# Will this change to a Trainium2 kernel pass its check?

The kernel runs 3 model parts in a row (retnet, hunyuan, clip) on the 8 cores of one Trainium2 chip. It is written with Tile and Bass and kept as a source tree under src/, which a build step joins into one file. The check builds it, runs it in the instruction-level simulator with the race detector on, and compares the outputs with a reference. The source before the change passes.

## The change

~~~diff
--- a/src/clip/config.py
+++ b/src/clip/config.py
@@ -54,7 +54,7 @@
     return [(at, min(size, count - at)) for at in range(0, count, size)]
 SCRATCH = {
     "probs": ("scores", 320, 7), "smask": ("scores", 640, 4), "rowmax": ("scores", 8, 8), "pt": ("scores", 512, 2),
-    "up_z": ("up", 512, 2), "tanh": ("up", 512, 2),
+    "up_z": ("up", 512, 2), "tanh": ("tanh", 512, 2),
     "ln_x": ("norm", 160, 2), "ln_c": ("norm", 320, 2), "ln_sq": ("norm", 160, 2), "ln_cg": ("norm", 320, 2),
     **{name: ("norm", 32, 2) for name in ("ln_var", "rs_y", "rs_r", "rs_p")},
     "fn_stats": ("io", 24, 2), **{name: ("io", 8, 2) for name in ("fn_mv", "fn_var", "fn_y", "fn_r", "fn_p")},
--- a/src/clip/loads.py
+++ b/src/clip/loads.py
@@ -26,7 +26,7 @@
     plan = [Group("gains", Load(raw, *gains)), Group("vec1", load_vectors(k, 1))]
     for name in ("w_k", "w_v", "w_q"):
         w = weight_tile(k, name, 0)
-        plan.append(Group(name, Load(w, (w[:, :, 0:QKV], k.ins[name][0].rearrange("(p m) f -> p m f", m=MT)))))
+        plan.append(Group(name, Load(w, (w[:, :, 0:QKV], k.ins[name][0].rearrange("(p m) f -> p m f", m=MT)), short=True)))
     return [*plan, Group("masks", load_masks(k)), Group("vec0", load_vectors(k, 0)), Group("vec2", load_vectors(k, 2))]
 def load_vectors(k, table):
     ins = k.ins
--- a/src/common/memory_map.py
+++ b/src/common/memory_map.py
@@ -59,7 +59,8 @@
     ("h.ffn_in",    21024, "h.cross", "h.ffn",   "high"),
     ("h.x2tok",      2112, "h.cross", "h.last"),
     ("h.gate",       5632, "h.cross", "h.ffn"),
-    ("h.wdn",       16896, "h.ffn",   "h.down"),
+    ("h.wdn",       12288, "h.cross", "h.down"),
+    ("h.wdn_rest",   4608, "h.cross", "h.down"),
     ("h.hid",        9216, "h.ffn",   "h.down"),
     ("h.ffn",       18560, "h.ffn",   "h.ffn",   "high"),
     ("h.sums_in",   16896, "h.ffn",   "h.last"),
@@ -81,7 +82,8 @@
     ("c.normed",     7680, "h.down",  "c.main",  "high"),
     ("c.wup_rest",  12800, "c.main",  "c.end"),
     ("c.wdown",     25600, "c.main",  "c.end"),
-    ("c.up",         8192, "c.main",  "c.end"),
+    ("c.up",         4096, "c.main",  "c.end"),
+    ("c.tanh",       4096, "c.main",  "c.end"),
     ("c.yall",      15360, "c.end",   "c.end"),
 )
 BANKS = {
--- a/src/hunyuan/layer.py
+++ b/src/hunyuan/layer.py
@@ -10,7 +10,7 @@
 from src.hunyuan.config import AHEAD, E, H, HALF, KT, M_TXT, NT, OWN, SL, T
 from src.hunyuan.cross import alloc_cross, centre, spread
 from src.hunyuan.ffn import alloc_down, alloc_ffn, fold_scale, fold_shift, residual_base, up_first
-from src.hunyuan.loads import first_plan, load_fourth, load_qkv, load_wco, load_wo_wcq
+from src.hunyuan.loads import first_plan, load_qkv, load_wco, load_wo_wcq
 from src.hunyuan.mod import finish_mod345, gate_rows, own_gate, split_gate
 from src.hunyuan.oproj import alloc_proj
 from src.hunyuan.plan import (
@@ -78,7 +78,7 @@
     L.block.share("c1", L.cAll[1][:], L.cT[:, 1, :, :], read="read")
 def feed_forward(L):
     enter(L, "ffn")
-    load_fourth(L)
+    L.stream.hold(L.rall[:])
     L.nc.scalar.preload_act_table(ACT.Gelu_apprx_tanh)
     alloc_ffn(L)
     finish_mod345(L, 0, 1)
--- a/src/hunyuan/loads.py
+++ b/src/hunyuan/loads.py
@@ -67,11 +67,11 @@
     L.wm345, upper, lower = plan_wmod(L, 33 * 128, 33 * 128, "wm345")
     L.wup = Tiled(lambda k: tile(L, "wup", "w_up", [128, k, HID], BF), KT, 3)
     w_up = L.wup.loads(L.ins["w_up"].rearrange("(t p) n -> p t n", p=128))
-    load_later(L, [*L.co_rest, *upper, *lower, *w_up], L.Vall[:])
-def load_fourth(L):
     src = L.ins["w_down"].rearrange("(t p) n -> p t n", p=128)
-    L.wdn = [tile(L, "wdn", "w_down", [128, HT, c1 - c0], BF) for c0, c1 in DOWN_COLS]
-    load_later(L, [Load(t, (t[:], src[:, :, c0:c1])) for t, (c0, c1) in zip(L.wdn, DOWN_COLS)], L.rall[:])
+    rooms = ("wdn", "wdn", "wdn_rest")
+    L.wdn = [tile(L, room, "w_down", [128, HT, c1 - c0], BF) for room, (c0, c1) in zip(rooms, DOWN_COLS)]
+    w_down = [Load(t, (t[:], src[:, :, c0:c1])) for t, (c0, c1) in zip(L.wdn, DOWN_COLS)]
+    load_later(L, [*L.co_rest, *upper, *lower, *w_up, *w_down], L.Vall[:])
 def load_later(L, loads, after=None):
     if after is not None:
         L.stream.hold(after)
--- a/src/hunyuan/plan.py
+++ b/src/hunyuan/plan.py
@@ -31,7 +31,7 @@
 ORDER_CROSS = """
 q0 cob q1 n0 q2 n1 s0 q3 n2 s1 t0 load s2 v0 n3 t1 s3 v1 t2 w22 m0 v2 t3 c0 v3 m1 share3 c1 m2 w14 c2
 """
-ORDER_UP = "d0 d1 u0 f0 u1 u2 f11 u3 u4 u5"
+ORDER_UP = "d0 d1 u0 u1 u2 f0 u3 u4 f11 u5"
 ORDER_DOWN = "d2 f2 d3 f3 d4 f4 d5 f5"
 RANK_DOWN = {2: -2, 3: -2, 4: 4, 5: 5}
 LAST_PRODUCT = "d5"
~~~

## Review

The diff splits h.wdn into two rooms that now open in h.cross, splits c.up, and moves the w_down loads into the third plan. This look at src/common/memory_map.py asks which other rooms live from h.cross to h.down and how the table's spans and the "high" mark are written.

~~~text
$ cat -n src/common/memory_map.py | sed -n '30,108p'
30	    ("h.wo",        30976, "r.down",  "h.proj"),
31	    ("h.text",       9728, "r.ffn",   "h.proj"),
32	    ("r.rows",      26880, "r.ffn",   "h.attn"),
33	    ("r.sum",        4096, "r.ffn",   "r.last"),
34	    ("h.keep",       4800, "r.out",   "h.last",  "high"),
35	    ("h.wm2",        5632, "r.ffn",   "h.qkv"),
36	    ("h.early",      7744, "r.out",   "h.qkv",   "high"),
37	    ("h.wm01",      11264, "r.out",   "r.out",   "high"),
38	    ("h.wqkv",      11616, "r.ffn",   "h.qkv",   "high"),
39	    ("h.mod",        1056, "r.out",   "h.proj",  "high"),
40	    ("h.heads",      8288, "r.down",  "h.attn",  "high"),
41	    ("h.z",          7552, "r.last",  "h.proj",  "high"),
42	    ("h.xh",        12288, "r.ffn",   "h.qkv"),
43	    ("h.hT",        16896, "r.last",  "h.qkv"),
44	    ("h.text_in",   13888, "h.qkv",   "h.cross", "high"),
45	    ("h.mix_in",     5632, "h.qkv",   "h.proj"),
46	    ("h.own",        1760, "h.qkv",   "h.proj",  "high"),
47	    ("h.soft",       2432, "h.qkv",   "h.attn",  "high"),
48	    ("h.pt",        13824, "h.attn",  "h.attn",  "high"),
49	    ("h.wcq",       30976, "h.qkv",   "h.cross"),
50	    ("h.wco",       30976, "h.attn",  "h.cross"),
51	    ("h.memT",       4096, "h.attn",  "h.proj"),
52	    ("h.stream",    10560, "h.proj",  "h.ffn"),
53	    ("h.proj",       5184, "h.proj",  "h.proj",  "high"),
54	    ("h.wm345",     16896, "h.cross", "h.cross", "high"),
55	    ("h.wup",       16896, "h.cross", "h.ffn"),
56	    ("h.cross",     17984, "h.cross", "h.cross"),
57	    ("h.qc",         3072, "h.cross", "h.cross"),
58	    ("h.centred",    2496, "h.cross", "h.ffn"),
59	    ("h.ffn_in",    21024, "h.cross", "h.ffn",   "high"),
60	    ("h.x2tok",      2112, "h.cross", "h.last"),
61	    ("h.gate",       5632, "h.cross", "h.ffn"),
62	    ("h.wdn",       16896, "h.ffn",   "h.down"),
63	    ("h.hid",        9216, "h.ffn",   "h.down"),
64	    ("h.ffn",       18560, "h.ffn",   "h.ffn",   "high"),
65	    ("h.sums_in",   16896, "h.ffn",   "h.last"),
66	    ("h.rows",      11264, "h.ffn",   "h.last"),
67	    ("c.scores",    23552, "h.last",  "c.end"),
68	    ("c.wo",         7680, "h.last",  "c.end"),
69	    ("c.norm",       8704, "h.last",  "c.end"),
70	    ("c.wup",       12800, "h.last",  "c.end"),
71	    ("h.down",      10560, "h.down",  "h.last"),
72	    ("c.stream",    46080, "h.down",  "c.end",   "high"),
73	    ("c.heads",     14720, "h.down",  "c.end",   "high"),
74	    ("c.wk",         6400, "h.ffn",   "c.main"),
75	    ("c.wv",         6400, "h.ffn",   "c.main"),
76	    ("c.wq",         7680, "h.ffn",   "c.main"),
77	    ("h.rows_late",  5632, "h.ffn",   "c.main"),
78	    ("c.masks",      2560, "h.ffn",   "c.end",   "high"),
79	    ("c.io",         3264, "h.ffn",   "c.end",   "high"),
80	    ("c.vectors",     992, "h.down",  "c.end",   "high"),
81	    ("c.normed",     7680, "h.down",  "c.main",  "high"),
82	    ("c.wup_rest",  12800, "c.main",  "c.end"),
83	    ("c.wdown",     25600, "c.main",  "c.end"),
84	    ("c.up",         8192, "c.main",  "c.end"),
85	    ("c.yall",      15360, "c.end",   "c.end"),
86	)
87	BANKS = {
88	    "r.all": (0, 1, 2, 3, 4, 5, 6, 7), "r.sum": (7,),
89	    "h.turn": (0, 1, 2), "h.qk": (3, 4), "h.v": (5, 6), "h.tq": (7,), "h.bias": (6,), "h.heads": (7,), "h.mod": (7, 3),
90	    "h.early": (0, 1, 2, 3, 4, 5), "h.late": (0, 1, 2, 0, 1, 5), "h.max": (0, 1), "h.row": (7,), "h.exp": (2, 4),
91	    "h.pv": (6,),
92	    "h.memT": (0, 1), "h.kv": (4, 5), "h.gain": (6,), "h.vectors": (6,), "h.own": (1, 2), "h.mix": (3,),
93	    "h.out": (0, 1, 2),
94	    "h.cq": (0, 1), "h.css": (2,), "h.cs": (3, 4, 7, 3, 0, 1, 4, 7), "h.ct": (5,), "h.cv": (6,), "h.mix2": (2,),
95	    "h.co": (0, 1, 7), "h.mean": (3,), "h.var": (4,), "h.gate": (5, 6),
96	    "h.bup": (7,), "h.x2": (6, 7), "h.up": (0, 1, 2, 3, 4, 5), "h.first": (6, 7), "h.down": (3, 4), "h.sum": (7,),
97	    "c.mm": (0, 1, 2), "c.s": (3, 4), "c.t": (5, 6),
98	}
99	WARM_BANK = 7
~~~

The table at lines 44-66 shows h.text_in, h.wcq, h.wco, h.stream, h.wm345, h.wup, h.cross, h.qc, h.centred, h.ffn_in, h.x2tok and h.gate alive in h.cross beside the two new rooms. Which code places these rooms and holds a load back?

~~~text
$ grep -rnE 'memory_map|"high"\)? ?[=:]|def (hold|enter|tile|place|load_later|later|open|close|room|push|pump)\b|\.hold\(|rall\b|load_fourth|load_third|load_later' src
src/hunyuan/layer.py:13:from src.hunyuan.loads import first_plan, load_fourth, load_qkv, load_wco, load_wo_wcq
src/hunyuan/layer.py:65:    L.rall = tile(L, "ffn_in", "rall", [128, 8, OWN], F32)
src/hunyuan/layer.py:69:    L.block = open_block(L, [L.m345, *L.cAll, L.rall, L.x2tok], ["c0", "c0 rest", "c1", "scale", "x2", "m345", "read"])
src/hunyuan/layer.py:77:    L.block.share("scale", L.rall[:], L.rstd[:], read="read")
src/hunyuan/layer.py:81:    load_fourth(L)
src/hunyuan/plan.py:13:from src.hunyuan.loads import load_third
src/hunyuan/plan.py:73:    "load": load_third, "m": turn_mix2, "c": co_part,
src/hunyuan/ffn.py:57:    nc.vector.tensor_tensor(u[:], up[:], L.rall[:, :, HALF * hf:HALF * hf + HALF], ALU.mult)
src/hunyuan/loads.py:57:    load_later(L, [*plan_wqkv(L), *m2[0], *m2[1], *plan_text(L), *plan_late_vectors(L)])
src/hunyuan/loads.py:61:    load_later(L, [*plan_o, *plan_cq], L.x[NT - 1][:])
src/hunyuan/loads.py:65:    load_later(L, plan_co[:4])
src/hunyuan/loads.py:66:def load_third(L):
src/hunyuan/loads.py:70:    load_later(L, [*L.co_rest, *upper, *lower, *w_up], L.Vall[:])
src/hunyuan/loads.py:71:def load_fourth(L):
src/hunyuan/loads.py:74:    load_later(L, [Load(t, (t[:], src[:, :, c0:c1])) for t, (c0, c1) in zip(L.wdn, DOWN_COLS)], L.rall[:])
src/hunyuan/loads.py:75:def load_later(L, loads, after=None):
src/hunyuan/loads.py:77:        L.stream.hold(after)
src/common/arena.py:2:from src.common.memory_map import BANKS, ROOMS, SBUF_BYTES, STAGES
src/common/arena.py:18:        if side == "high":
src/common/arena.py:44:    def place(self, name, shape, dtype, offset):
src/common/arena.py:48:    def tile(self, name, shape, dtype, at=None):
src/common/arena.py:53:        def place(k, name, shape, dtype):
src/common/arena.py:61:def enter(L, stage):
src/common/arena.py:63:def tile(L, room, name, shape, dtype, at=None):
src/common/arena.py:79:    def enter(self, stage):
src/common/arena.py:85:    def place(self, name, shape, dtype, offset):
src/common/stream.py:84:    def hold(self, *aps):
src/common/exchange.py:11:    def open(self, landing, slots, stream=None, alternate=False):
src/common/exchange.py:22:    def close(self):
src/common/program.py:30:    def close(self):
src/common/program.py:40:    def room(self, name):
src/clip/layer.py:3:from src.common.memory_map import WARM_BANK
src/clip/layer.py:34:    def tile(self, name, shape, dtype, room):
src/build.py:181:    def place(name):
~~~

The result points to arena.py for placing and to stream.py line 84 for holding, and layer.py line 65 puts rall in ffn_in. This read of src/common/arena.py asks how rooms get their offsets, what the "high" side does, and how a tile is given its place in a room.

~~~text
$ cat -n src/common/arena.py | sed -n '1,80p'
1	from src.common.basics import BYTES, F32
2	from src.common.memory_map import BANKS, ROOMS, SBUF_BYTES, STAGES
3	GRAIN = 32
4	BANK_BYTES = 2048
5	def width(shape, dtype):
6	    size = BYTES[dtype]
7	    for n in shape[1:]:
8	        size *= n
9	    return -(-size // GRAIN) * GRAIN
10	def lay_out(rooms):
11	    when = {room[0]: tuple(STAGES.index(stage) for stage in room[2:4]) for room in rooms}
12	    assert len(when) == len(rooms), "two rooms of one name"
13	    places = {}
14	    for name, size, *_, side in (room if len(room) == 5 else (*room, "low") for room in rooms):
15	        born, dies = when[name]
16	        assert born <= dies and size % GRAIN == 0, name
17	        taken = [places[o] for o in places if when[o][0] <= dies and born <= when[o][1]]
18	        if side == "high":
19	            taken = [(SBUF_BYTES - first - other, other) for first, other in taken]
20	        at = 0
21	        for first, other in sorted(taken):
22	            if at + size <= first:
23	                break
24	            at = max(at, first + other)
25	        assert at + size <= SBUF_BYTES, f"no place for {name}: it would end at {at + size}"
26	        places[name] = (SBUF_BYTES - at - size if side == "high" else at), size
27	    return places
28	class Ring:
29	    def __init__(self, place, name, shape, dtype, n):
30	        self.place, self.name, self.shape, self.dtype, self.n, self.turn = place, name, shape, dtype, n, 0
31	    def next(self, shape=None, dtype=None):
32	        k, self.turn = self.turn % self.n, self.turn + 1
33	        return self.place(k, self.name, shape or self.shape, dtype or self.dtype)
34	class Room:
35	    def __init__(self, arena, name, stages, first, size):
36	        self.arena, self.name, self.stages, self.first, self.size = arena, name, stages, first, size
37	        self.used, self.end, self.turns = 0, 0, {}
38	    def take(self, size, at):
39	        if at is None:
40	            at, self.used = self.used, self.used + size
41	        self.end = max(self.end, at + size)
42	        assert self.end <= self.size, f"room {self.name} ends at {self.size}, not {self.end}"
43	        return self.first + at
44	    def place(self, name, shape, dtype, offset):
45	        born, dies = self.stages
46	        assert born <= self.arena.stage <= dies, f"{name} in {self.name}, which is not in use in {STAGES[self.arena.stage]}"
47	        return self.arena.place(name, shape, dtype, offset)
48	    def tile(self, name, shape, dtype, at=None):
49	        return self.place(name, shape, dtype, self.take(width(shape, dtype), at))
50	    def ring(self, name, shape, dtype, n, at=None):
51	        size = width(shape, dtype)
52	        first = self.take(n * size, at)
53	        def place(k, name, shape, dtype):
54	            assert width(shape, dtype) <= size, name
55	            return self.place(name, shape, dtype, first + k * size)
56	        return Ring(place, name, shape, dtype, n)
57	    def next(self, name, shape, dtype, n=2):
58	        if name not in self.turns:
59	            self.turns[name] = self.ring(name, shape, dtype, n)
60	        return self.turns[name].next(shape, dtype)
61	def enter(L, stage):
62	    L.arena.enter(f"{L.letter}.{stage}")
63	def tile(L, room, name, shape, dtype, at=None):
64	    return L.room(room).tile(name, shape, dtype, at)
65	def ring(L, room, name, shape, dtype, n, at=None):
66	    return L.room(room).ring(name, shape, dtype, n, at)
67	def scratch(L, room, name, shape, dtype=F32, n=2):
68	    return L.room(room).next(name, shape, dtype, n)
69	def bank(L, use, shape, dtype=F32):
70	    return L.arena.rings[f"{L.letter}.{use}"].next(shape, dtype)
71	class Arena:
72	    def __init__(self, tc, stack):
73	        self.sbuf = stack.enter_context(tc.sbuf_pool(name="arena", bufs=1))
74	        self.psum = stack.enter_context(tc.psum_pool(name="banks", bufs=1))
75	        self.serial, self.stage = 0, 0
76	        places, stages = lay_out(ROOMS), {room[0]: tuple(map(STAGES.index, room[2:4])) for room in ROOMS}
77	        self.rooms = {name: Room(self, name, stages[name], *places[name]) for name in places}
78	        self.rings = {use: self.bank_ring(use, banks) for use, banks in BANKS.items()}
79	    def enter(self, stage):
80	        assert STAGES.index(stage) >= self.stage, f"{stage} comes before {STAGES[self.stage]}"
~~~

The hold that feed_forward now calls by itself is defined in src/common/stream.py at line 84, as the grep showed. This read asks what later loads of the stream wait for.

~~~text
$ cat -n src/common/stream.py | sed -n '1,80p'
1	from contextlib import contextmanager
2	from src.common.order import after as wait_for
3	from src.common.order import seen_by
4	RING = 28
5	DMA = 16
6	SHORT = 352
7	def in_runs(out, src):
8	    n, every = out.shape[-1], slice(None)
9	    count = next(c for c in range(1, n + 1) if n % c == 0 and n // c <= SHORT)
10	    cols = [slice(i * n // count, (i + 1) * n // count) for i in range(count)]
11	    if len(out.shape) == 4:
12	        parts = [(every, every, i, c) for i in range(out.shape[2]) for c in cols]
13	    elif len(out.shape) == 3 and count == 1 and out.shape[1] * n > SHORT:
14	        parts = [(every, slice(i, None, 2)) for i in range(2)]
15	    else:
16	        parts = [(every,) * (len(out.shape) - 1) + (c,) for c in cols]
17	    return [(out[p], src[p]) for p in parts]
18	class Load:
19	    def __init__(self, tile, *parts, queue="sync", short=False):
20	        self.tile, self.queue = tile, queue
21	        self.parts = [piece for part in parts for piece in in_runs(*part)] if short else parts
22	class Group:
23	    def __init__(self, name, *loads, behind=None, marked=False):
24	        self.name, self.loads, self.behind, self.marked = name, loads, behind, marked
25	        self.count = DMA * sum(len(load.parts) for load in loads)
26	        self.by_pool = any(load.queue == "gpsimd" for load in loads)
27	class Tiled:
28	    def __init__(self, make, n, per):
29	        self.per = per
30	        self.chunks = [(k0, min(per, n - k0), make(min(per, n - k0))) for k0 in range(0, n, per)]
31	    def row(self, kt):
32	        return self.chunks[kt // self.per][2][:, kt % self.per]
33	    def loads(self, src, short=False):
34	        return [Load(t, (t[:], src[:, k0:k0 + k]), short=short) for k0, k, t in self.chunks]
35	class Table:
36	    def __init__(self, rows):
37	        self.rows, self.parts, self.at, self.used = rows, [], {}, 0
38	    def add(self, name, *vectors):
39	        self.at.setdefault(name, self.used)
40	        for src in vectors:
41	            n = src.shape[0] // 128
42	            self.parts.append((self.rows[self.used:self.used + n, :], src.rearrange("(m p) -> m p", p=128)))
43	            self.used += n
44	    def load(self):
45	        return Load(self.rows, *self.parts)
46	class Stream:
47	    def __init__(self, tc):
48	        self.tc, self.nc = tc, tc.nc
49	        self.ring = [tc.alloc_semaphore(f"load{i}") for i in range(RING)]
50	        self.turn, self.loads = 0, []
51	    def semaphore(self, group):
52	        if group.marked or group.by_pool:
53	            return self.tc.alloc_semaphore("load_" + group.name)
54	        self.turn += 1
55	        return self.ring[(self.turn - 1) % RING]
56	    @contextmanager
57	    def section(self, name, plan, done=None):
58	        assert sum(not (g.marked or g.by_pool) for g in plan) <= RING, "two groups in flight would share a semaphore"
59	        marks = {g.name: (self.semaphore(g), g.count) for g in plan}
60	        finished = [] if done is not None else plan
61	        done = {} if done is None else done
62	        done.update({marks[g.name]: [load.tile[:] for load in g.loads if g in finished] for g in plan if not g.marked})
63	        with self.nc.named_scope("load_" + name), self.tc.tile_critical(name=name, done=done):
64	            for e in plan:
65	                for load in e.loads:
66	                    queue = getattr(self.nc, load.queue)
67	                    if e.behind is not None:
68	                        queue.wait_ge(*marks[e.behind])
69	                    for out, src in load.parts:
70	                        queue.dma_start(out=out, in_=src).then_inc(marks[e.name][0], DMA)
71	            yield marks
72	    def wait(self, engine, mark, name):
73	        with self.tc.tile_critical(name=name, done={}):
74	            engine.wait_ge(*mark)
75	    def load(self, out, src, queue="sync", after=None, depth=None, reason="loads go between the exchanges"):
76	        dma = getattr(self.nc, queue).dma_start(out=out, in_=src)
77	        if depth is not None:
78	            if len(self.loads) >= depth:
79	                wait_for(self, dma, self.loads[-depth], "limit the loads in flight")
80	            self.loads.append(dma)
~~~

In arena.py lines 10-27 rooms are placed first-fit in table order, low or high, and line 25 stops the build when one does not fit; stream.py lines 75-80 order loads by depth where one is given, and the lines past 80 are unread. This read asks for SBUF_BYTES, STAGES and the earlier rooms, so offsets can be computed.

~~~text
$ cat -n src/common/memory_map.py | sed -n '1,31p'
1	STAGES = (
2	    "r.start", "r.attn", "r.out", "r.ffn", "r.down", "r.last",
3	    "h.qkv", "h.attn", "h.proj", "h.cross", "h.ffn", "h.down", "h.last",
4	    "c.main", "c.end",
5	)
6	SBUF_BYTES = 212832
7	ROOMS = (
8	    ("const",         544, "r.start", "c.end"),
9	    ("r.stats",       384, "r.start", "r.out"),
10	    ("r.xs",         3072, "r.start", "r.out"),
11	    ("r.x1",         6144, "r.attn",  "r.last"),
12	    ("r.x1r",        8256, "r.attn",  "r.out"),
13	    ("r.small",      2112, "r.start", "r.ffn"),
14	    ("r.sends",      5728, "r.attn",  "r.ffn"),
15	    ("r.wup",       16384, "r.attn",  "r.ffn"),
16	    ("r.wo",        16384, "r.attn",  "r.out"),
17	    ("r.mix",       49152, "r.start", "r.out"),
18	    ("r.xts",       24672, "r.start", "r.attn"),
19	    ("r.fade",       3072, "r.start", "r.attn"),
20	    ("r.proj",      56320, "r.start", "r.attn"),
21	    ("r.heads",     12288, "r.start", "r.attn"),
22	    ("r.cycle",      8192, "r.start", "r.attn"),
23	    ("r.wdn",       16384, "r.out",   "r.down"),
24	    ("r.recv",      24576, "r.out",   "r.last"),
25	    ("r.parts",     12288, "r.out",   "r.last"),
26	    ("r.x1r_late",  16512, "r.out",   "r.ffn"),
27	    ("r.hid",        8192, "r.out",   "r.down"),
28	    ("r.y",          3360, "r.ffn",   "h.qkv"),
29	    ("r.own_rows",   4096, "r.ffn",   "h.proj"),
30	    ("h.wo",        30976, "r.down",  "h.proj"),
31	    ("h.text",       9728, "r.ffn",   "h.proj"),
~~~

The stream.py lines printed so far end inside load, just before hold. This read of its last lines asks on which queue hold waits, for what, and how load orders itself after it; the moved w_down loads and the bare hold in feed_forward depend on that.

~~~text
$ cat -n src/common/stream.py | sed -n '75,120p'
75	    def load(self, out, src, queue="sync", after=None, depth=None, reason="loads go between the exchanges"):
76	        dma = getattr(self.nc, queue).dma_start(out=out, in_=src)
77	        if depth is not None:
78	            if len(self.loads) >= depth:
79	                wait_for(self, dma, self.loads[-depth], "limit the loads in flight")
80	            self.loads.append(dma)
81	        if after is not None:
82	            wait_for(self, dma, after, reason)
83	        return dma
84	    def hold(self, *aps):
85	        seen_by(self.nc.sync, *aps)
~~~

The hunk in src/hunyuan/loads.py moves the w_down loads to load_third behind L.Vall. This read asks what load_later does with queue and order, how the tiles are sized, and what is queued in the plans around it.

~~~text
$ cat -n src/hunyuan/loads.py | sed -n '1,80p'
1	from src.common.arena import tile
2	from src.common.basics import BF, row_of
3	from src.common.stream import Group, Load, Table, Tiled
4	from src.hunyuan.config import D, D_TXT, DOWN_COLS, E, HID, HT, KT, NT, SL
5	def plan_cond(L):
6	    L.cond = L.keep("cond", [1, SL], BF)
7	    return [Load(L.cond, (L.cond[:], L.ins["cond"][:, :]), queue="scalar")]
8	def plan_early_vectors(L):
9	    ins = L.ins
10	    L.bm01r = tile(L, "early", "bm01r", [1, 2 * D], BF)
11	    L.bqkvr = tile(L, "early", "bqkvr", [1, 3 * SL], BF)
12	    L.hrows = tile(L, "early", "hrows", [20, E], BF)
13	    biases = [(L.bqkvr[:, i * SL:(i + 1) * SL], row_of(ins[n])) for i, n in enumerate(("b_q", "b_k", "b_v"))]
14	    heads = [(L.hrows[i:i + 1, :], row_of(ins[n])) for i, n in enumerate(("g_qn", "g_kn", "g_cqn", "g_ckn"))]
15	    return [
16	        Load(L.bm01r, (L.bm01r[:], row_of(ins["b_mod"][0:2 * D])), queue="scalar"),
17	        Load(L.bqkvr, *biases, queue="scalar"),
18	        Load(L.hrows, *heads, (L.hrows[4:20, :], ins["b_cq"].rearrange("(h e) -> h e", e=E)), queue="scalar"),
19	    ]
20	def plan_late_vectors(L):
21	    ins = L.ins
22	    L.table = Table(L.keep("vrows", [83, 128], BF))
23	    L.table.add("b_mod", ins["b_mod"][2 * D:6 * D])
24	    for name in ("b_o", "b_co", "b_down", "b_up"):
25	        L.table.add(name, ins[name][:])
26	    L.bckv = L.keep("bckv", [128, 2 * SL], BF)
27	    every = [row_of(ins[n]).to_broadcast([128, SL]) for n in ("b_ck", "b_cv")]
28	    return [L.table.load(), Load(L.bckv, (L.bckv[:, 0:SL], every[0]), (L.bckv[:, SL:2 * SL], every[1]))]
29	def plan_wmod(L, c0, n, room, pieces=1, short=False):
30	    m, src = n // pieces, L.ins["w_mod"]
31	    tiles = [(tile(L, room, "wma", [128, m], BF), tile(L, room, "wmb", [48, m], BF)) for _ in range(pieces)]
32	    cols = [slice(c0 + i * m, c0 + i * m + m) for i in range(pieces)]
33	    upper = [Load(wa, (wa[:], src[0:128, c]), short=short) for (wa, _), c in zip(tiles, cols)]
34	    lower = [Load(wb, (wb[:], src[128:176, c]), short=short) for (_, wb), c in zip(tiles, cols)]
35	    return tiles, upper, lower
36	def plan_wqkv(L):
37	    L.wqkv = [tile(L, "wqkv", "wqkv", [128, KT, SL], BF) for _ in range(3)]
38	    sources = (L.ins[name].rearrange("(p t) n -> p t n", t=KT) for name in ("w_q", "w_k", "w_v"))
39	    return [Load(t, (t[:], src), short=True) for t, src in zip(L.wqkv, sources)]
40	def plan_text(L):
41	    L.memx = tile(L, "text", "memx", [128, 2, D_TXT], BF)
42	    L.wckv = tile(L, "text", "wckv", [128, 2, 8, SL], BF)
43	    weights = [(L.wckv[:, i, :, :], L.ins[n].rearrange("(p t) n -> p t n", t=8)) for i, n in enumerate(("w_ck", "w_cv"))]
44	    mem = L.ins["mem"].rearrange("(t p) n -> p t n", p=128)
45	    return [Load(L.memx, (L.memx[:], mem), short=True), Load(L.wckv, *weights, short=True)]
46	def plan_square(L, name, room, rows="(t p) n -> p t n", per=2, short=False):
47	    w = Tiled(lambda k: tile(L, room, name, [128, k, D], BF), KT, per)
48	    return w, w.loads(L.ins[name].rearrange(rows, p=128), short)
49	def first_plan(L):
50	    L.wm01, upper, lower = plan_wmod(L, 0, 22 * 128, "wm01", pieces=2, short=True)
51	    return [
52	        Group("cond", *plan_cond(L)), Group("early", *plan_early_vectors(L)),
53	        *(Group(f"m01 {i}", load) for i, load in enumerate(upper)), Group("m01 rest", *lower),
54	    ]
55	def load_qkv(L):
56	    L.wm2, *m2 = plan_wmod(L, 22 * 128, 11 * 128, "wm2", short=True)
57	    load_later(L, [*plan_wqkv(L), *m2[0], *m2[1], *plan_text(L), *plan_late_vectors(L)])
58	def load_wo_wcq(L):
59	    L.wo, plan_o = plan_square(L, "w_o", "wo", rows="(p t) n -> p t n")
60	    L.wcq, plan_cq = plan_square(L, "w_cq", "wcq")
61	    load_later(L, [*plan_o, *plan_cq], L.x[NT - 1][:])
62	def load_wco(L):
63	    L.wco, plan_co = plan_square(L, "w_co", "wco", short=True)
64	    L.co_rest = plan_co[4:]
65	    load_later(L, plan_co[:4])
66	def load_third(L):
67	    L.wm345, upper, lower = plan_wmod(L, 33 * 128, 33 * 128, "wm345")
68	    L.wup = Tiled(lambda k: tile(L, "wup", "w_up", [128, k, HID], BF), KT, 3)
69	    w_up = L.wup.loads(L.ins["w_up"].rearrange("(t p) n -> p t n", p=128))
70	    load_later(L, [*L.co_rest, *upper, *lower, *w_up], L.Vall[:])
71	def load_fourth(L):
72	    src = L.ins["w_down"].rearrange("(t p) n -> p t n", p=128)
73	    L.wdn = [tile(L, "wdn", "w_down", [128, HT, c1 - c0], BF) for c0, c1 in DOWN_COLS]
74	    load_later(L, [Load(t, (t[:], src[:, :, c0:c1])) for t, (c0, c1) in zip(L.wdn, DOWN_COLS)], L.rall[:])
75	def load_later(L, loads, after=None):
76	    if after is not None:
77	        L.stream.hold(after)
78	    for load in loads:
79	        for out, src in load.parts:
80	            L.stream.load(out, src)
~~~

The hunk in src/hunyuan/layer.py replaces load_fourth by a hold on rall. This read asks when each stage is entered and when L.Vall and rall are made.

~~~text
$ cat -n src/hunyuan/layer.py | sed -n '22,101p'
22	class Hunyuan(Layer):
23	    letter = "h"
24	    def keep(self, name, shape, dtype=F32):
25	        return tile(self, "keep", name, shape, dtype)
26	def prefetch(L, before):
27	    setup_constants(L)
28	    L.spare = lambda shape: bank(before, "all", shape)
29	    L.m01, L.m2 = (tile(L, "mod", f"mall{n}", [128, 8, n], F32) for n in (22, 11))
30	    alloc_qkv(L)
31	    with L.stream.section("first", first_plan(L)):
32	        pass
33	def early(L, order):
34	    run(L, order, STEPS)
35	def take_rows(L, rows):
36	    L.x, L.x_width = rows.tiles, rows.width
37	    L.xown = flat(rows.layer.own_rows[:]).bitcast(BF)
38	    load_qkv(L)
39	def start_products(L):
40	    L.hT = tile(L, "hT", "hT", [128, KT, T], BF)
41	def attention(L, store):
42	    enter(L, "qkv")
43	    load_wo_wcq(L)
44	    L.Kall = tile(L, "text_in", "Kall", [128, 8, 2, M_TXT], BF)
45	    L.Vall = tile(L, "text_in", "Vall", [128, 8, 2, 2, E + 1], BF)
46	    L.mixg = [tile(L, "mix_in", f"mixg{hf}", [HALF, 8, SL], BF) for hf in range(2)]
47	    L.block = open_block(L, [L.m2, L.Kall, L.Vall, *L.mixg], ["m2", "k", "v", ("mix", 0), ("mix", 1), "read"])
48	    alloc_text(L)
49	    alloc_attention(L)
50	    run(L, ORDER_QKV, STEPS)
51	    enter(L, "attn")
52	    run(L, ORDER_ATTENTION, STEPS)
53	    load_wco(L)
54	    store()
55	    L.nc.scalar.preload_act_table_set("natural_log_exp_and_others")
56	def project(L):
57	    enter(L, "proj")
58	    alloc_proj(L)
59	    run(L, ORDER_PROJ, STEPS)
60	def cross(L):
61	    enter(L, "cross")
62	    L.rstd = tile(L, "centred", "rstd", [128, OWN], F32)
63	    L.cT = tile(L, "centred", "cT", [128, 2, KT, HALF], BF)
64	    L.qc = tile(L, "qc", "qc", [E, H, OWN], BF)
65	    L.rall = tile(L, "ffn_in", "rall", [128, 8, OWN], F32)
66	    L.cAll = [tile(L, "ffn_in", "cAll", [128, 8, KT, HALF], BF) for _ in range(2)]
67	    L.m345 = tile(L, "ffn_in", "mall33", [128, 8, 33], F32)
68	    L.x2tok = tile(L, "x2tok", "x2tok", [128, NT, SL], BF)
69	    L.block = open_block(L, [L.m345, *L.cAll, L.rall, L.x2tok], ["c0", "c0 rest", "c1", "scale", "x2", "m345", "read"])
70	    L.x2T = L.xpT
71	    alloc_cross(L)
72	    run(L, ORDER_CROSS, STEPS)
73	    centre(L)
74	    for slot, k0, k1 in (("c0", 0, AHEAD), ("c0 rest", AHEAD, KT)):
75	        L.block.share(slot, L.cAll[0][:, :, k0:k1, :], L.cT[:, 0, k0:k1, :], read="read")
76	    spread(L)
77	    L.block.share("scale", L.rall[:], L.rstd[:], read="read")
78	    L.block.share("c1", L.cAll[1][:], L.cT[:, 1, :, :], read="read")
79	def feed_forward(L):
80	    enter(L, "ffn")
81	    load_fourth(L)
82	    L.nc.scalar.preload_act_table(ACT.Gelu_apprx_tanh)
83	    alloc_ffn(L)
84	    finish_mod345(L, 0, 1)
85	    fold_shift(L)
86	    finish_mod345(L, 2)
87	    split_gate(L)
88	    for g in (0, 4, 8):
89	        gate_rows(L, g)
90	    fold_scale(L)
91	    residual_base(L)
92	    own_gate(L)
93	    warm_up(L, L.arena.bank("warm", [128, 512], F32, 6), 2)
94	    up_first(L)
95	def second_half(L):
96	    travelling = L.block
97	    L.recv = [tile(L, "sums_in", "recv", [128, 8, SL], BF) for _ in range(NT)]
98	    L.pairs = [tile(L, room, "rows", [128, 2, 8, SL], BF) for room in ("rows", "rows", "rows_late")]
99	    L.block = open_block(L, [*L.recv, *L.pairs], [*(("sum", tt) for tt in range(NT)), *range(NT)], stream="sums")
100	    L.rows = Rows(L, L.block, [L.pairs[tt // 2][:, tt % 2] for tt in range(NT)], SL)
101	    run(L, ORDER_UP, STEPS)
~~~

stream.py line 85 makes hold a seen_by on sync, and the hunk in loads.py puts w_down behind L.Vall; by first-fit the new rooms start at 65504 and 48736, over r.rows and h.text. The new ORDER_UP in src/hunyuan/plan.py moves f0 and f11. What do steps d, u and f run?

~~~text
$ cat -n src/hunyuan/plan.py | sed -n '22,100p'
22	    warm_up(L, L.arena.bank("warm", [128, 512], F32, b), n)
23	ORDER_QKV = """
24	mm2 tq0 tq1 norm2 ln4 ap4 mm3 tq2 turn4 norm3 ln5 ap5 mm4 turn5 tq3 norm4 mm5 norm5 max1 tq4 share2 tq5
25	"""
26	ORDER_ATTENTION = """
27	late0 w36 R0 late1 E00 R1 M200 E01 M210 M201 E02 M211 M202 E10 M212 V00 R2 M300 E11 V01 M310 M301 E12 M311 V02
28	M302 E20 M312 V10 R3 E21 V11 E22 V12 X0 E30 V20 E31 V21 E32 text V22 V30 V31 V32 X1
29	"""
30	ORDER_PROJ = "kv0 tn0 kv1 tn1 vec add2 base tm0 w97 tm1 gain tell o0 o4 o8"
31	ORDER_CROSS = """
32	q0 cob q1 n0 q2 n1 s0 q3 n2 s1 t0 load s2 v0 n3 t1 s3 v1 t2 w22 m0 v2 t3 c0 v3 m1 share3 c1 m2 w14 c2
33	"""
34	ORDER_UP = "d0 d1 u0 f0 u1 u2 f11 u3 u4 u5"
35	ORDER_DOWN = "d2 f2 d3 f3 d4 f4 d5 f5"
36	RANK_DOWN = {2: -2, 3: -2, 4: 4, 5: 5}
37	LAST_PRODUCT = "d5"
38	def down_steps(L, word):
39	    kind, tt = word[0], int(word[1])
40	    step = lambda name: run(L, name, STEPS)
41	    if kind == "d":
42	        for i, (c0, c1) in enumerate(DOWN_COLS):
43	            yield Cost(("pe", mm(c1 - c0, HT)), rank=RANK_DOWN[tt])
44	            step(f"p{tt}{i}")
45	            def move(i=i, cost=act(c1 - c0), last=c1 == D):
46	                yield Cost(("act", cost), rank=-2)
47	                step(f"e{tt}{i}")
48	                if last:
49	                    yield Cost(("pool", 0.3), ("ring", 2.4), join=True, sets=("sum", tt), lag=2.5, rank=-2)
50	                    step(f"give{tt}")
51	            yield Fork(move())
52	    else:
53	        def finish():
54	            yield Cost(("pe", 0.9), needs=[("sum", tt)], rank=-2)
55	            step(f"sum{tt}")
56	            yield Cost(("dve", 0.7), join=True, rank=-2)
57	            step(f"gated{tt}")
58	            yield Cost(("pool", 0.3), ("ring", 2.2), join=True, sets=("rows", tt), lag=2.5, rank=-2)
59	            step(f"hand{tt}")
60	        yield Fork(finish())
61	SHARE = {0: share_mod01, 2: share_mod2, 3: share_mod345}
62	ADD = {0: finish_mod01, 2: finish_mod2}
63	STEPS = {
64	    "cond": silu_cond, "open": open_mod, "table": norm_table, "early": turn_early_vectors, "heads": alloc_heads,
65	    "share": lambda L, k: SHARE[k](L),
66	    "add": lambda L, k: ADD[k](L), "w": warm_pe,
67	    "turn": turn_tiles, "bias": spread_qkv_bias, "ln": ln_stats, "ap": ln_apply, "mm": qkv_matmul, "norm": qkv_norm,
68	    "hv": turn_head_vectors, "tq": qk_turn, "max": early_max,
69	    "late": late_max, "E": exp_scores, "V": weigh_values, "M": maxima, "R": max_row, "X": share_mix, "text": text_turn,
70	    "kv": text_kv, "tn": text_norm, "vec": turn_vectors, "base": residual_base, "tm": turn_mix, "gain": text_gain,
71	    "tell": text_share, "o": o_group,
72	    "q": cq_group, "cob": add_co_bias, "n": cq_norm, "s": cross_scores, "t": cross_turn, "v": cross_values,
73	    "load": load_third, "m": turn_mix2, "c": co_part,
74	    "u": up_second, "d": down_matmul, "f": down_finish,
75	    "p": down_part, "e": down_move, "give": down_send, "sum": add_up_pe, "gated": gate_and_residual, "hand": send_rows,
76	}
~~~

The rest of second_half and the steps named in ORDER_UP decide the bank order: BANKS gives h.up banks 0 to 5 and h.down banks 3 and 4. This read of src/hunyuan/ffn.py, which the grep showed using rall, asks which bank each up, down and finish step takes and frees.

~~~text
$ cat -n src/hunyuan/ffn.py | sed -n '40,119p'
40	    L.xb = tile(L, "ffn", "xb", [128, KT, OWN], BF)
41	    L.nc.vector.tensor_tensor(L.xb[:], L.x2T[:], bcast(gb[:], 2, OWN), ALU.add)
42	@scoped
43	def residual_rows(L):
44	    L.x2rows = tile(L, "ffn", "x2rows", [OWN, D], BF)
45	    for m0, m1 in ((0, 6), (6, KT)):
46	        tp = bank(L, "x2", [128, 8, 128], BF)
47	        transpose_each(L, tp[0:OWN], [L.xb[:, m, :] for m in range(m0, m1)])
48	        affine(L, ENG.Activation, L.x2rows[:, 128 * m0:128 * m1], flat(tp[0:OWN, 0:m1 - m0, :]))
49	    L.block.share("x2", L.x2tok[:], L.x2rows[:], pattern("R (t j) (S n) -> S (R j) t n", j=16, n=SL))
50	def hidden(L, kt, ht):
51	    return L.wup.row(kt)[:, 128 * ht:128 * ht + 128]
52	def up_matmul(L, up, hf, ht, kt):
53	    L.nc.tensor.matmul(up[:], hidden(L, kt, ht), L.cAll[hf][:, :, kt, :], start=kt == 0, stop=kt == KT - 1)
54	def up_finish(L, up, hf, ht):
55	    nc = L.nc
56	    u = L.u3.next()
57	    nc.vector.tensor_tensor(u[:], up[:], L.rall[:, :, HALF * hf:HALF * hf + HALF], ALU.mult)
58	    dst = L.hid[:, ht, 3 * hf:3 * hf + 3, :].rearrange("p i (r j) -> p r i j", r=8)
59	    nc.scalar.activation(dst, u[:].rearrange("p r (i j) -> p r i j", j=16), ACT.Gelu_apprx_tanh, bias=L.bup[:, ht:ht + 1])
60	@scoped
61	def up_first(L):
62	    ups = [bank(L, "up", [128, 8, HALF]) for _ in range(HT)]
63	    for kt in range(AHEAD):
64	        for ht in range(HT):
65	            up_matmul(L, ups[ht], 0, ht, kt)
66	    residual_rows(L)
67	    for ht in range(HT):
68	        for kt in range(AHEAD, KT):
69	            up_matmul(L, ups[ht], 0, ht, kt)
70	        up_finish(L, ups[ht], 0, ht)
71	@scoped
72	def up_second(L, ht):
73	    up = bank(L, "up", [128, 8, HALF])
74	    for kt in range(KT):
75	        up_matmul(L, up, 1, ht, kt)
76	    up_finish(L, up, 1, ht)
77	def down_matmul(L, tt):
78	    for i in range(len(DOWN_COLS)):
79	        down_part(L, tt, i)
80	        down_move(L, tt, i)
81	    down_send(L, tt)
82	@scoped
83	def down_part(L, tt, i):
84	    if not i:
85	        L.sums[tt] = L.part.next(), {}
86	    c0, c1 = DOWN_COLS[i]
87	    d = L.sums[tt][1][i] = bank(L, "first" if tt < 2 else "down", [128, 512])
88	    product(L, d[:, 0:c1 - c0], ((L.hid[:, ht, tt, :], L.wdn[i][:, ht, :]) for ht in range(HT)))
89	@scoped
90	def down_move(L, tt, i):
91	    (part, banks), (c0, c1) = L.sums[tt], DOWN_COLS[i]
92	    affine(L, ENG.Activation, part[:, c0:c1], banks[i][:, 0:c1 - c0])
93	@scoped
94	def down_send(L, tt):
95	    L.block.share(("sum", tt), L.recv[tt][:], L.sums[tt][0][:], pattern("R p (S n) -> S p R n", n=SL))
96	@scoped
97	def down_finish(L, tt, on_pe=False):
98	    (add_up_pe if on_pe else add_up)(L, tt)
99	    gate_and_residual(L, tt)
100	    send_rows(L, tt)
101	def add_up(L, tt):
102	    r, t4, vector = L.recv[tt], L.t4.next(), L.nc.vector
103	    vector.tensor_tensor(t4[:], r[:, 0:4, :], r[:, 4:8, :], ALU.add)
104	    vector.tensor_tensor(t4[:, 0:2, :], t4[:, 0:2, :], t4[:, 2:4, :], ALU.add)
105	    vector.tensor_tensor(t4[:, 0, :], t4[:, 0, :], t4[:, 1, :], ALU.add)
106	    L.totals[tt] = t4[:, 0, :]
107	def add_up_pe(L, tt):
108	    ps = bank(L, "sum", [128, SL])
109	    product(L, ps[:], ((L.ident[:], L.recv[tt][:, i, :]) for i in range(8)))
110	    L.totals[tt] = ps[:]
111	def gate_and_residual(L, tt):
112	    t = L.gated.next()
113	    L.nc.vector.tensor_tensor(t[:], L.totals[tt], L.gsl[:], ALU.mult)
114	    o = L.totals[tt] = L.o.next()
115	    L.nc.vector.tensor_tensor(o[:], t[:], L.x2tok[:, tt, :], ALU.add)
116	def send_rows(L, tt):
117	    L.rows.send(tt, tt, L.totals[tt][:])
~~~

BANKS puts d0 and d1 on 6 and 7 and down_move empties them within d (ffn.py lines 77-92), so the later f11 strands no up bank. First-fit moves h.rows to 26656-37920, where h.cross and h.qc were, as a landing. What does src/common/exchange.py, from the earlier grep, do with the landings to keep remote writes off freed bytes?

~~~text
$ cat -n src/common/exchange.py | sed -n '1,80p'
1	from src.common.basics import GROUPS, flat
2	RING = 36
3	GATHER = {"repeat": "R p f -> S p R f"}
4	def pattern(rearrange, **sizes):
5	    return {"rearrange": rearrange, "sizes": sizes}
6	def open_block(L, landing, slots, stream=None, alternate=False):
7	    return L.exchange.open(landing, slots, stream, alternate)
8	class Exchange:
9	    def __init__(self, tc):
10	        self.tc, self.opened, self.taken = tc, None, 0
11	    def open(self, landing, slots, stream=None, alternate=False):
12	        self.close()
13	        names = list(slots)
14	        if not self.taken:
15	            names = [None] * (RING - len(names)) + names
16	        self.taken += len(names)
17	        self.opened = self.tc.collective(
18	            replica_groups=GROUPS, sems=len(names), shared_outs=[t[:] for t in landing], stream=stream,
19	            alternate_barrier_sems=alternate,
20	        )
21	        return Block(self.tc, self.opened.__enter__(), names)
22	    def close(self):
23	        if self.opened is not None:
24	            self.opened.__exit__(None, None, None)
25	            self.opened = None
26	class Block:
27	    def __init__(self, tc, cc, names):
28	        self.tc, self.cc, self.sem = tc, cc, dict(zip(names, cc.sems))
29	        self.unread = []
30	    def share(self, slot, dst, src, how=GATHER, read=None, alone=False):
31	        if how is GATHER:
32	            dst, src = flat(dst, 2), flat(src)
33	        inc = self.cc.remote_dma_broadcast_einops(
34	            dst, src, remote_sem=self.sem[slot], local_sem=None if read is None else self.sem[read], **how)
35	        self.cc.wait_inc(self.sem[slot], inc, acquire=[dst], block_collective=alone)
36	        if read is not None:
37	            self.unread.append((read, self.tc.nc.gpsimd.remote_dma_broadcast_local_sem_inc, [src]))
38	    def settle(self):
39	        for read in dict.fromkeys(read for read, _, _ in self.unread):
40	            sends = [(count, sources) for slot, count, sources in self.unread if slot == read]
41	            self.cc.wait_inc(
42	                self.sem[read], sum(count for count, _ in sends),
43	                acquire_for_writing=[ap for _, sources in sends for ap in sources], block_collective=True)
44	        self.unread = []
~~~

exchange.py lines 11-20 hand the landings to tc.collective as shared_outs; its waits are not in these lines, so that guard is unproven here. First-fit now puts c.wup_rest at 24096-36896 over h.rows, and c.wk and the start of c.wv over h.wco. Where are stages entered, sections emitted, blocks settled and h.down tiles made?

~~~text
$ grep -rnE 'enter\((L|after|nxt|clip|C)?,? ?"(ffn|down|last|main|end)"|arena\.enter\("|alloc_down|travelling|\.settle|LAST_PRODUCT|wup_rest|"wdown|\.section\(|second_half|"up"|"tanh"|"wdn|DOWN_COLS =|L\.(part|o|t4|gated) = ' src
src/retnet/startup.py:20:    with L.stream.section("startup", start_plan(L), done) as marks:
src/retnet/layer.py:58:    enter(L, "ffn")
src/retnet/layer.py:67:    enter(L, "down")
src/retnet/loads.py:73:    L.wdn = Tiled(lambda n: tile(L, "wdn", "wdn", [P, n, D], BF), NE, 2)
src/hunyuan/config.py:14:DOWN_COLS = ((0, 512), (512, 1024), (1024, D))
src/hunyuan/layer.py:12:from src.hunyuan.ffn import alloc_down, alloc_ffn, fold_scale, fold_shift, residual_base, up_first
src/hunyuan/layer.py:17:    ORDER_ATTENTION, ORDER_CROSS, LAST_PRODUCT, ORDER_DOWN, ORDER_PROJ, ORDER_QKV, ORDER_UP, STEPS, down_steps,
src/hunyuan/layer.py:31:    with L.stream.section("first", first_plan(L)):
src/hunyuan/layer.py:80:    enter(L, "ffn")
src/hunyuan/layer.py:95:def second_half(L):
src/hunyuan/layer.py:96:    travelling = L.block
src/hunyuan/layer.py:102:    travelling.settle()
src/hunyuan/layer.py:104:    alloc_down(L, "down", 3, 0)
src/hunyuan/layer.py:107:        if word == LAST_PRODUCT:
src/hunyuan/layer.py:108:            enter(L, "last")
src/hunyuan/text.py:43:    L.block.settle()
src/hunyuan/plan.py:37:LAST_PRODUCT = "d5"
src/hunyuan/ffn.py:12:    alloc_down(L, "ffn", 2, 1)
src/hunyuan/ffn.py:13:def alloc_down(L, room, parts, sums):
src/hunyuan/ffn.py:14:    L.part = ring(L, room, "part", [128, D], BF, parts)
src/hunyuan/ffn.py:16:        L.t4 = ring(L, room, "t4", [128, 4, SL], F32, sums)
src/hunyuan/ffn.py:17:    L.gated = ring(L, room, "gated", [128, SL], F32, 2)
src/hunyuan/ffn.py:18:    L.o = ring(L, room, "o", [128, SL], BF, 2)
src/hunyuan/ffn.py:62:    ups = [bank(L, "up", [128, 8, HALF]) for _ in range(HT)]
src/hunyuan/ffn.py:73:    up = bank(L, "up", [128, 8, HALF])
src/hunyuan/loads.py:73:    L.wdn = [tile(L, "wdn", "w_down", [128, HT, c1 - c0], BF) for c0, c1 in DOWN_COLS]
src/schedule.py:43:        hunyuan.second_half(H)
src/common/memory_map.py:82:    ("c.wup_rest",  12800, "c.main",  "c.end"),
src/common/arms.py:36:            self.settle(len(self.reading) - 1)
src/common/arms.py:38:        self.settle(len(self.reads) - 1)
src/clip/config.py:57:    "up_z": ("up", 512, 2), "tanh": ("up", 512, 2),
src/clip/layer.py:106:    with k.stream.section("clip", prefetch_plan(k)):
src/clip/layer.py:135:    k.sends.settle()
src/clip/layer.py:136:    k.outs.settle()
src/clip/plan.py:3:DEPTH = {"qkv": (None, 1), "o": (2, 1), "up": (2, 1), "down": (2, 2)}
src/clip/ffn.py:27:    t = k.scratch("tanh", [P, 512], F32)[:, :cols]
src/clip/loads.py:14:    PARTS = {"w_up": ("wup", "wup_rest"), "w_down": ("wdown",)}
src/clip/loads.py:85:        for name in ("up", "down"):
src/clip/loads.py:90:                if name == "up" and not l and m == MT // 2:
src/clip/loads.py:93:                if name == "up" and not l and m == MT // 2:
~~~

The grep gave DOWN_COLS as 0-512, 512-1024 and 1024-D, sections at clip/layer.py line 106, settle at layer.py line 102 and enter last under LAST_PRODUCT at lines 107-108; it did not show where c.wup_rest and c.wdown loads are emitted or what lines 107-108 precede. Those stay open. Does the changed kernel pass the check?

## Verdict

1. The change loads w_down in cross instead of ffn, moves f0 and f11 later, splits c.up and cuts the clip's first weights into shorter runs.
2. Space: first-fit (arena.py 10-27) puts h.wdn at 65504-77792, below h.wco at 81824, and h.wdn_rest at 48736-53344, below h.stream at 54944. Of their former owners, r.rows and h.text end at h.attn and h.proj. The later rooms fit too.
3. Loads: before, load_fourth waited for rall (loads.py 66-80); now w_down follows w_up behind L.Vall. The bare hold keeps sync behind rall (stream.py 84-85). The wait on earlier readers of the bytes likely comes from Tile; arena.py past line 80 was not read.
4. Banks: d0 and d1 use 6 and 7, emptied within d (ffn.py 77-92); up uses 0-5. Later f0 and f11 hold no bank that u needs.
5. Landings: h.rows moves to 26656-37920, over h.cross and h.qc, both ended. exchange.py 17-20 passes landings to tc.collective; its barrier was not read, so this is open and weighs most.
6. Semaphores: Group.count follows the number of parts (stream.py 25), so shorter runs raise count and wait together.
7. Open: c.wup_rest at 24096-36896 now lies over h.rows, and c.wup over h.wdn; the emission of those loads and the lines around layer.py 107-108 were not read. The room spans likely cover them. Outcome: likely passes.

Forecast: passes.

## The check

~~~text
tile_stack_retnet_hunyuan_clip.py: 50 modules, 3168 lines
Relative error of output 0 in the simulator: 4.580e-03
Relative error of output 1 in the simulator: 5.369e-03
Relative error of output 2 in the simulator: 6.724e-03
1 passed
~~~

## What the pass rests on

The changed kernel passed, so the open points closed, though the run does not show by which lines. A w_down tile laid over a tile still read in cross would test the choice of rooms. What does Arena.place do when a new tile covers bytes of an earlier one, in the lines of src/common/arena.py past 79?

~~~text
$ cat -n src/common/arena.py | sed -n '79,115p'
79	    def enter(self, stage):
80	        assert STAGES.index(stage) >= self.stage, f"{stage} comes before {STAGES[self.stage]}"
81	        self.stage = STAGES.index(stage)
82	    def check(self):
83	        wide = {room.name: (room.size, room.end) for room in self.rooms.values() if room.end != room.size}
84	        assert not wide, f"rooms with other bytes than were used: {wide}"
85	    def place(self, name, shape, dtype, offset):
86	        self.serial += 1
87	        return self.sbuf.tile(shape, dtype, name=f"{name}_{self.serial}", offset=offset)
88	    def bank(self, name, shape, dtype, b):
89	        self.serial += 1
90	        return self.psum.tile(shape, dtype, name=f"{name}_{self.serial}", offset=BANK_BYTES * b)
91	    def bank_ring(self, use, banks):
92	        return Ring(lambda k, name, shape, dtype: self.bank(name, shape, dtype, banks[k]), use, None, None, len(banks))
~~~

layer.py line 70 takes L.x2T from L.xpT, and ffn.py line 41 reads L.x2T in the residual, in ffn. h.stream lies at 54944-65504 through h.ffn by first-fit. Which tiles are made in the stream, gate and wdn rooms, and which lines read them after load_third has run?

~~~text
$ grep -rnE '"stream",|xpT|x2T|"gate"|L\.wdn\b' src/hunyuan
src/hunyuan/cross.py:15:    L.mix2T = tile(L, "cross", "mix2T", [128, KT, OWN], BF)
src/hunyuan/cross.py:83:    affine(L, ENG.DVE, L.mix2T[:, m0:m1, :], tp[:, 0:m1 - m0, :])
src/hunyuan/cross.py:98:                slots.append((L.coacc[g // 4][:, mm, :], weight, L.mix2T[:, kt, :], mm == 0 and kt == 0, kt == KT - 1))
src/hunyuan/cross.py:103:    L.nc.vector.tensor_tensor(L.x2T[:, g:g + n, :], acc[:, 0:n, :], L.x1T[:, g:g + n, :], ALU.add)
src/hunyuan/cross.py:104:    affine(L, ENG.Activation, L.x2b[:, g:g + n, :], L.x2T[:, g:g + n, :])
src/hunyuan/cross.py:111:            L.cT[:, hf, :, :], bcast(mean[:, ts], 1, KT), -1.0 / D, L.x2T[:, :, ts], ALU.mult, ALU.add)
src/hunyuan/layer.py:70:    L.x2T = L.xpT
src/hunyuan/mod.py:60:    L.gate = tile(L, "gate", "gate", [128, D], F32)
src/hunyuan/mod.py:66:    ps = bank(L, "gate", [128, 4, 128])
src/hunyuan/ffn.py:41:    L.nc.vector.tensor_tensor(L.xb[:], L.x2T[:], bcast(gb[:], 2, OWN), ALU.add)
src/hunyuan/ffn.py:88:    product(L, d[:, 0:c1 - c0], ((L.hid[:, ht, tt, :], L.wdn[i][:, ht, :]) for ht in range(HT)))
src/hunyuan/loads.py:72:    L.wdn = [tile(L, room, "w_down", [128, HT, c1 - c0], BF) for room, (c0, c1) in zip(rooms, DOWN_COLS)]
src/hunyuan/loads.py:73:    w_down = [Load(t, (t[:], src[:, :, c0:c1])) for t, (c0, c1) in zip(L.wdn, DOWN_COLS)]
src/hunyuan/oproj.py:8:    L.xpT = tile(L, "stream", "xpT", [128, KT, OWN], F32)
src/hunyuan/oproj.py:9:    L.x1T = tile(L, "stream", "x1T", [128, KT, OWN], F32)
src/hunyuan/oproj.py:10:    L.x1b = tile(L, "stream", "x1b", [128, KT, OWN], BF)
src/hunyuan/oproj.py:21:        nc.vector.tensor_tensor(L.xpT[:, m0:m1, :], tp[:, 0:m1 - m0, :], bcast(L.gb[:, m0:m1], 2, OWN), ALU.add)
src/hunyuan/oproj.py:37:    nc.vector.tensor_tensor(L.x1T[:, g:g + n, :], u[:, 0:n, :], L.xpT[:, g:g + n, :], ALU.add)
~~~

The earlier grep over src showed alloc_down, LAST_PRODUCT and enter last at src/hunyuan/layer.py lines 104, 107 and 108. This read of src/hunyuan/layer.py asks where the travelling settle, the enter of last and the steps of ORDER_DOWN stand, to see when w_down is last read.

~~~text
$ cat -n src/hunyuan/layer.py | sed -n '95,125p'
95	def second_half(L):
96	    travelling = L.block
97	    L.recv = [tile(L, "sums_in", "recv", [128, 8, SL], BF) for _ in range(NT)]
98	    L.pairs = [tile(L, room, "rows", [128, 2, 8, SL], BF) for room in ("rows", "rows", "rows_late")]
99	    L.block = open_block(L, [*L.recv, *L.pairs], [*(("sum", tt) for tt in range(NT)), *range(NT)], stream="sums")
100	    L.rows = Rows(L, L.block, [L.pairs[tt // 2][:, tt % 2] for tt in range(NT)], SL)
101	    run(L, ORDER_UP, STEPS)
102	    travelling.settle()
103	def down(L):
104	    alloc_down(L, "down", 3, 0)
105	    for word in ORDER_DOWN.split():
106	        yield from down_steps(L, word)
107	        if word == LAST_PRODUCT:
108	            enter(L, "last")
109	            yield Cost(("pe", 0.0), sets="products")
110	    yield Cost(("dve", 0.0), gather=True, sets="summed")
~~~

arena.py lines 85-87 pass each tile to sbuf_pool's tile with a fixed offset; oproj.py line 8 puts xpT first in h.stream, and cross.py lines 103-111 and ffn.py line 41 use it as x2T after load. Where does lib/concourse treat a new tile on covered bytes and the release of the earlier tile?

~~~text
$ grep -rnE 'overlap|released?[ _](when|at|after|on|by|tile|slot|the|old|prev)|last use|waiting for tile slot|offset: .*None|implicit(ly)? releas|auto.?release' lib/concourse
(library or docs, not printed)
~~~

The grep did not show the release rule itself; it pointed to lib/concourse/tile_rust.pyi line 128, where a pool's tile takes an offset. This read of that file asks what it states about the offset of a pool's tile.

~~~text
$ cat -n lib/concourse/tile_rust.pyi | sed -n '95,174p'
(library or docs, not printed)
~~~

The lines read did not show Tile's release rule: tile_rust.pyi lines 111-129 give a signature with offset as one parameter among many. In loads.py lines 66-74 w_up and w_down share one plan, and ORDER_UP puts d0 ahead of u0. This patch puts the last w_down piece on the first w_up chunk. Does the kernel still build and run?

The early load is safe because the third w_down tile has bytes of its own, h.wdn_rest, beside the live h.wup. d0 reads that tile (ffn.py line 88) before u0 reads w_up (lines 71-76) in ORDER_UP. If it lies on the first w_up chunk, its load must wait until up_second has finished with w_up, while d0, ahead of u0 on the same matmul engine, waits for the load. Tile's scheduler should find that cycle at the build.

~~~diff
--- a/src/common/memory_map.py
+++ b/src/common/memory_map.py
@@ -60,7 +60,6 @@
     ("h.x2tok",      2112, "h.cross", "h.last"),
     ("h.gate",       5632, "h.cross", "h.ffn"),
     ("h.wdn",       12288, "h.cross", "h.down"),
-    ("h.wdn_rest",   4608, "h.cross", "h.down"),
     ("h.hid",        9216, "h.ffn",   "h.down"),
     ("h.ffn",       18560, "h.ffn",   "h.ffn",   "high"),
     ("h.sums_in",   16896, "h.ffn",   "h.last"),
--- a/src/hunyuan/loads.py
+++ b/src/hunyuan/loads.py
@@ -68,8 +68,8 @@
     L.wup = Tiled(lambda k: tile(L, "wup", "w_up", [128, k, HID], BF), KT, 3)
     w_up = L.wup.loads(L.ins["w_up"].rearrange("(t p) n -> p t n", p=128))
     src = L.ins["w_down"].rearrange("(t p) n -> p t n", p=128)
-    rooms = ("wdn", "wdn", "wdn_rest")
-    L.wdn = [tile(L, room, "w_down", [128, HT, c1 - c0], BF) for room, (c0, c1) in zip(rooms, DOWN_COLS)]
+    rooms = (("wdn", None), ("wdn", None), ("wup", 0))
+    L.wdn = [tile(L, room, "w_down", [128, HT, c1 - c0], BF, at) for (room, at), (c0, c1) in zip(rooms, DOWN_COLS)]
     w_down = [Load(t, (t[:], src[:, :, c0:c1])) for t, (c0, c1) in zip(L.wdn, DOWN_COLS)]
     load_later(L, [*L.co_rest, *upper, *lower, *w_up, *w_down], L.Vall[:])
 def load_later(L, loads, after=None):
~~~

Likely a deadlock at the build: Tile's scheduler should report a wait for a tile slot, the w_down tile in h.wup waiting for the release of the first w_up chunk.

~~~text
tile_stack_retnet_hunyuan_clip.py: 50 modules, 3167 lines
E   concourse.bass_interp.DeadlockException: Deadlock detected!
E   Tile w_down_601_3806 (needed by I-3824, InstDMACopy from src/common/stream.py:76) is waiting for a slot of tag 'offset=544 bytes=4608 bufs=1 align_bytes=32' of pool 'arena' (bufs=1); all of that tag's slots are held by w_up_595_3800.
E   If the tiles on a line above must be live at the same time, raise bufs= for their tag or give some of them another tag.
E   If tiles on the same bytes must be live at the same time, give one of them other bytes, for example with offset= or a larger ring window.
Core 0 deadlocked waiting for tile slot w_down_601_3806 (space=SB, bytes=589824, tag=Some("offset=544 bytes=4608 bufs=1 align_bytes=32_arena_95")) in I-3824
(cores stuck: [0]; every core's waits and its program are in check.log)
1 failed
~~~

## Why

The changed kernel passed. load_third in src/hunyuan/loads.py now issues the w_down loads after the w_up loads in one plan, and src/common/memory_map.py gives w_down the rooms h.wdn and h.wdn_rest, apart from h.wup. In ORDER_UP d0 reads all three w_down tiles while u0 to u5 have yet to read w_up. With the third w_down tile laid on the first w_up chunk, Tile's scheduler stopped at the build: w_down_601_3806 waited for the slot that w_up_595_3800 held. That bears out separate bytes for this pair; the runs do not isolate the order of d0 and u0, the hold on rall, the h.rows landing or the rest of the change. In these runs, w_down tiles apart from w_up passed, and one on the first w_up chunk, with d0 ahead of u0, deadlocked at the build.

Read before the verdict: src/common/memory_map.py:30-108, src/common/arena.py:1-80, src/common/stream.py:1-80, src/common/memory_map.py:1-31, src/common/stream.py:75-120, src/hunyuan/loads.py:1-80, src/hunyuan/layer.py:22-101, src/hunyuan/plan.py:22-100, src/hunyuan/ffn.py:40-119, src/common/exchange.py:1-80.
